# Will this change to a Trainium2 kernel pass its check?

The kernel runs 3 model parts in a row (bitnet, griffin, tinyllama) on the 8 cores of one Trainium2 chip. It is written with Tile and Bass and kept as a source tree under src/, which a build step joins into one file. The check builds it, runs it in the instruction-level simulator with the race detector on, and compares the outputs with a reference. The source before the change passes.

## The change

~~~diff
--- a/src/bitnet/ffn.py
+++ b/src/bitnet/ffn.py
@@ -2,6 +2,7 @@
 from src.bitnet.embed import take_half
 from src.bitnet.wo import own_outputs, project_own
 from src.common.base import AF, OP, P
+from src.common.gated import Job, run
 from src.common.linear import Output
 from src.common.stream import Weight
 def rest_weights(k, wg, wu):
@@ -13,43 +14,54 @@
     return Weight(tiles, 4)
 def clear_rests(k, gathered):
     k.nc.vector.memset(gathered[3][32:REST_AT], 0.0)
+def activate(r3):
+    def steps(s, job, ready):
+        nc, (a, b, c, mine) = s.k.nc, job.tiles
+        n = job.rows
+        s.wait(nc.scalar, *ready)
+        relu = s.signal(nc.scalar.activation(a[:n], job.gate_view, AF.Relu), "act")
+        s.wait(nc.scalar, relu)
+        square = s.signal(nc.scalar.activation(b[:n], a[:n], AF.Square), "act")
+        s.wait(nc.vector, *ready)
+        scaled = s.signal(nc.vector.tensor_tensor(c[:n], job.lift_view, r3[:n], op=OP.mult), "dve")
+        s.wait(nc.vector, square, scaled)
+        return s.signal(nc.vector.tensor_tensor(mine[:n], b[:n], c[:n], op=OP.mult), "dve")
+    return steps
+def make_job(k, i, gate, lift, sources, banks, views=None, rows=P):
+    tiles = [k.tile(name) for name in (*(f"b_h_{n}{i}" for n in "abc"), f"b_hid_mine{i}")]
+    job = Job(gate, lift, sources, tiles, banks)
+    job.gate_view, job.lift_view = views or (gate.view, lift.view)
+    job.rows = rows
+    return job
 def up(k, ex, gathered, chunks, rstd, wg, wu, wr):
     nc, sources = k.nc, model_chunks(chunks)
-    outputs = {}
-    def start(i):
-        for n, w in enumerate((wg, wu)):
-            outputs[i, n] = Output(k.arena.bank("gu")[:, 0:T], w, slice(i, 3 * P, 3))
-    def finish(i, rest):
-        for n in range(2):
-            outputs[i, n].add(k, rest, True)
-    def combine(i, gate, lift, rows):
-        names = [f"b_h_{n}{i}" for n in "abc"] + [f"b_hid_mine{i}"]
-        a, b, c, mine = (k.tile(name)[:rows] for name in names)
-        nc.scalar.activation(a, gate, AF.Relu)
-        nc.scalar.activation(b, a, AF.Square)
-        nc.vector.tensor_tensor(c, lift, r3[:rows], op=OP.mult)
-        nc.vector.tensor_tensor(mine, b, c, op=OP.mult)
-        return mine
-    last = Output(k.arena.bank("rest")[:REST_ROWS, 0:T], wr, slice(0, REST_ROWS))
-    last.add(k, sources[0], False)
-    start(0)
-    for n in range(2):
-        outputs[0, n].add(k, sources[0], False)
-    rest = sources[1] + sources[2]
+    def pair(i):
+        banks = [k.arena.bank("gu") for _ in range(2)]
+        return banks, [Output(bank[:, 0:T], w, slice(i, 3 * P, 3)) for bank, w in zip(banks, (wg, wu))]
+    bank = k.arena.bank("rest")
+    last = Output(bank[:REST_ROWS, 0:T], wr, slice(0, REST_ROWS))
+    banks0, first = pair(0)
+    for out in (last, *first):
+        out.add(k, sources[0], False)
+    left = sources[1] + sources[2]
     rstd.totals()
-    last.add(k, rest, True)
-    finish(0, rest)
-    r3 = rstd.spread()
-    lift = k.tile("b_h_d3")[:REST]
-    nc.scalar.copy(lift, last.view[REST_AT:REST_ROWS])
-    mine = combine(3, last.view[0:REST], lift, REST)
+    for out in (last, *first):
+        out.add(k, left, True)
+    r3, lift = rstd.spread(), k.tile("b_h_d3")
+    nc.scalar.copy(lift[:REST], last.view[REST_AT:REST_ROWS])
+    jobs = [
+        make_job(k, 3, last, None, None, [bank], (last.view[0:REST], lift[:REST]), REST),
+        make_job(k, 0, *first, None, banks0),
+    ]
+    for i in (1, 2):
+        banks, outputs = pair(i)
+        jobs.append(make_job(k, i, *outputs, sources[0] + left, banks))
+    run(k, "b_up", jobs, activate(r3))
+    mine = jobs[0].tiles[3][:REST]
     ex.gather(gathered[3][0:REST, 1:9, :], mine)
     ex.gather(gathered[3][REST_AT:REST_ROWS, 0:8, :], mine)
     for i in range(3):
-        if i:
-            start(i)
-            finish(i, sources[0] + rest)
-        ex.gather(gathered[i][:], combine(i, outputs[i, 0].view, outputs[i, 1].view, P))
+        ex.gather(gathered[i][:], jobs[1 + i].tiles[3][:])
 def down(k, chunks, weights, x1, done):
     y = []
     def finish(i):
--- a/src/bitnet/plan.py
+++ b/src/bitnet/plan.py
@@ -67,9 +67,9 @@
     *[(f"b_hidh{i}", [P, 8, HALF], BF, 5, 5) for i in THREE],
     ("b_hidh3", [P, 4, HALF], BF, 5, 5),
     *[(f"b_y{i}", [P, WIDTH[i]], BF, 5, 8) for i in THREE],
-    ("b_y_mine", [P, 3, 256], BF, 6, 8),
-    ("b_y_half", [P, 2, P], BF, 6, 8),
-    ("b_y_all", [P, 8, 3, 256], BF, 6, 13),
-    ("b_y_shared", [P, 8, 2, P], BF, 6, 13),
+    ("b_y_mine", [P, 3, 256], BF, 6, 12),
+    ("b_y_half", [P, 2, P], BF, 6, 12),
+    ("b_y_all", [P, 8, 3, 256], BF, 11, 13),
+    ("b_y_shared", [P, 8, 2, P], BF, 11, 13),
 ]
 
--- /dev/null
+++ b/src/common/gated.py
@@ -0,0 +1,18 @@
+from src.common.section import Section
+class Job:
+    def __init__(self, gate, lift, sources, tiles, banks):
+        self.gate, self.lift, self.sources, self.tiles, self.banks = gate, lift, sources, tiles, banks
+def run(k, name, jobs, activate):
+    with Section(k, name, ("pe", "act", "dve")) as s:
+        for job in jobs:
+            ready = []
+            if job.sources is not None:
+                job.gate.add(k, job.sources, True)
+                last = job.lift.add(k, job.sources, True)
+                ready = [s.signal(last, "pe")]
+            mark = activate(s, job, ready)
+            *scratch, result = job.tiles
+            s.finished(result, mark)
+            for tile in (*scratch, *job.banks):
+                s.finished(tile)
+
--- a/src/common/kernel.py
+++ b/src/common/kernel.py
@@ -15,7 +15,13 @@
 class Kernel:
     def __init__(self, tc, ins, outs, arena):
         self.tc, self.nc, self.ins, self.outs, self.arena = tc, tc.nc, ins, outs, arena
-        self.turn = 0
+        self.turn, self.sections, self.section_sems = 0, {}, {}
+    def section_semaphore(self, engine):
+        self.sections[engine] = n = self.sections.get(engine, 0) + 1
+        key = engine, n % 2
+        if key not in self.section_sems:
+            self.section_sems[key] = self.tc.alloc_semaphore(f"section_{engine}{n % 2}")
+        return self.section_sems[key]
     def tile(self, name):
         return self.arena.tile(name)
 
--- a/src/common/linear.py
+++ b/src/common/linear.py
@@ -6,8 +6,9 @@
         for n, (tile, moving) in enumerate(sources):
             stop = last and n == len(sources) - 1
             weights = self.weights(tile, self.columns)[: moving.shape[0]]
-            k.nc.tensor.matmul(self.view, weights, moving, start=not self.started, stop=stop, skip_group_check=self.shared)
+            inst = k.nc.tensor.matmul(self.view, weights, moving, start=not self.started, stop=stop, skip_group_check=self.shared)
             self.started = True
+        return inst
 def project(k, view, weights, columns, sources):
     Output(view, weights, columns).add(k, sources, True)
 def waves(k, outputs, chunks, early, done):
--- /dev/null
+++ b/src/common/section.py
@@ -0,0 +1,31 @@
+class Section:
+    def __init__(self, k, name, engines):
+        self.k, self.name = k, name
+        self.sems = {e: k.section_semaphore(e) for e in engines}
+        self.count = dict.fromkeys(engines, 0)
+        self.tiles = {}
+    def __enter__(self):
+        self.done = {}
+        self.guard = self.k.tc.tile_critical(name=self.name, done=self.done)
+        self.guard.__enter__()
+        return self
+    def signal(self, inst, engine) -> tuple[str, int]:
+        inst.then_inc(self.sems[engine], 1)
+        self.count[engine] += 1
+        return engine, self.count[engine]
+    def wait(self, on, *marks):
+        for engine, value in marks:
+            on.wait_ge(self.sems[engine], value)
+    def finished(self, tile, *marks):
+        for mark in marks or [(engine, None) for engine in self.sems]:
+            self.tiles.setdefault(mark, []).append(tile)
+    def __exit__(self, *error):
+        if error[0] is None:
+            for engine, total in self.count.items():
+                assert total, f"{self.name}: {engine} never signals"
+                ends = self.tiles.pop((engine, None), [])
+                self.tiles.setdefault((engine, total), []).extend(ends)
+            for (engine, value), tiles in sorted(self.tiles.items()):
+                self.done[self.sems[engine], value] = [t[:] for t in tiles]
+        return self.guard.__exit__(*error)
+
--- a/src/griffin/ffn.py
+++ b/src/griffin/ffn.py
@@ -1,4 +1,5 @@
 from src.common.base import AF, OP
+from src.common.gated import Job, run
 from src.common.linear import Output, waves
 from src.griffin.config import HIDDEN_COLUMNS, OWN_COLUMNS, T, chunk_sources
 def output_projection(k, ex, handover, chunks, weights, x):
@@ -11,28 +12,35 @@
     waves(k, outputs, chunk_sources(chunks), 1, done)
     handover.send_squares(ex)
     return x1
+def activate(r):
+    def steps(s, job, ready):
+        nc, (a, b, c, mine) = s.k.nc, job.tiles
+        s.wait(nc.vector, *ready)
+        gate = s.signal(nc.vector.tensor_tensor(a[:], job.gate.view, r[:], op=OP.mult), "dve")
+        lift = s.signal(nc.vector.tensor_tensor(c[:], job.lift.view, r[:], op=OP.mult), "dve")
+        s.wait(nc.scalar, gate)
+        gelu = s.signal(nc.scalar.activation(b[:], a[:], AF.Gelu_apprx_tanh), "act")
+        s.wait(nc.vector, gelu, lift)
+        return s.signal(nc.vector.tensor_tensor(mine[:], b[:], c[:], op=OP.mult), "dve")
+    return steps
 def up(k, ex, gathered, chunks, rstd, wg, wup):
-    nc, (first, rest) = k.nc, chunk_sources(chunks)
-    r, outputs = None, []
+    (first, rest), jobs = chunk_sources(chunks), []
     for i in range(4):
         bank = k.arena.bank("gu")
-        outputs.append([Output(bank[:, n * T : (n + 1) * T], w, HIDDEN_COLUMNS[i], fresh=n == 0) for n, w in enumerate((wg, wup))])
-        if i < 2:
-            for out in outputs[i]:
-                out.add(k, first, False)
+        outputs = [Output(bank[:, n * T : (n + 1) * T], w, HIDDEN_COLUMNS[i], fresh=n == 0) for n, w in enumerate((wg, wup))]
+        tiles = [k.tile(name) for name in (*(f"g_h_{n}{i}" for n in "abc"), f"g_hid_mine{i}")]
+        jobs.append(Job(*outputs, first + rest if i > 1 else None, tiles, [bank]))
+    for job in jobs[:2]:
+        for out in (job.gate, job.lift):
+            out.add(k, first, False)
     rstd.totals()
-    for i, (gate, lift) in enumerate(outputs):
-        left = rest if i < 2 else first + rest
-        gate.add(k, left, True)
-        lift.add(k, left, True)
-        r = r or rstd.spread()
-        a, b, c = (k.tile(f"g_h_{n}{i}") for n in "abc")
-        mine = k.tile(f"g_hid_mine{i}")
-        nc.vector.tensor_tensor(a[:], gate.view, r[:], op=OP.mult)
-        nc.scalar.activation(b[:], a[:], AF.Gelu_apprx_tanh)
-        nc.vector.tensor_tensor(c[:], lift.view, r[:], op=OP.mult)
-        nc.vector.tensor_tensor(mine[:], b[:], c[:], op=OP.mult)
-        ex.gather(gathered[i][:], mine[:])
+    for job in jobs[:2]:
+        for out in (job.gate, job.lift):
+            out.add(k, rest, True)
+    r = rstd.spread()
+    run(k, "g_up", jobs, activate(r))
+    for job, chunk in zip(jobs, gathered):
+        ex.gather(chunk[:], job.tiles[3][:])
 def down(k, chunks, weights, x1, done):
     y = k.tile("g_y")
     def finish(i):
--- a/src/schedule.py
+++ b/src/schedule.py
@@ -116,12 +116,12 @@
     return y, handover
 def griffin_layer(k, y0, handover):
     w = k.stream
-    x, out0 = [y0[i][:, 0:256] for i in range(2)], result.tiles(k)
+    x = [y0[i][:, 0:256] for i in range(2)]
     gathered = [k.tile(f"g_u{i}") for i in range(2)]
-    with exchange(k, [*gathered, *out0]) as ex:
+    with exchange(k, gathered) as ex:
         rstd = Rstd(k, "g_n1", handover.rows, GRIFFIN_D)
         own_u, side = branches.branches(k, ex, gathered, handover.chunks, rstd, w["g_wu"], w["g_wy"])
-        result.send(k, ex, out0, result.turn_output(k, y0))
+    out0 = result.turn_output(k, y0)
     w.window(6, gathered[1][:, 0, :])
     k.blocks = cache.query_blocks(k)
     gates.load_table(k, 0, AF.Exp)
@@ -145,17 +145,18 @@
     return y, kT, gathered, out0
 def tinyllama_layer(k, y1, gathered, kT, out0):
     w = k.stream
-    mixed, every = k.tile("t_mix"), k.tile("g_y_all")
+    mixed, every = k.tile("t_mix"), [*result.tiles(k), k.tile("g_y_all")]
     x = two.own_input(k, y1)
     out1 = gresult.turn_output(k, y1)
     half = tqkv.take_half(k, gathered)
-    with exchange(k, [mixed, every]) as ex:
-        gresult.send(k, ex, every, out1)
+    with exchange(k, [mixed, *every]) as ex:
+        result.send(k, ex, every[:2], out0)
+        gresult.send(k, ex, every[2], out1)
         ps = tqkv.project(k, half, w["t_wq"], w["t_wk"], w["t_wv"])
         qk, v = tqkv.scale_rows(k, *ps, tqkv.rstd(k, half))
         roped = tqkv.rotate(k, qk, k.tiny_tables)
         tattend.attend(k, ex, mixed, roped, v, k.blocks, kT, w)
-    store_on_first(k, [*result.stores(k, *out0), *gresult.stores(k, every)])
+    store_on_first(k, [*result.stores(k, *every[:2]), *gresult.stores(k, every[2])])
     two.output_projection(k, mixed, w["t_wo"], x)
 def run(tc, ins, outs):
     plan = [*consts.PLAN, *landed_plan(LANDED), *vectors.plan(15), *BITNET, *GRIFFIN, *TINYLLAMA]
~~~

## Review

The diff moves b_y_all and b_y_shared from phase 6 to phase 11 in src/bitnet/plan.py and moves their send from griffin_layer to tinyllama_layer. Which lines of src name b_y tiles, turn_output, exchange( and the arena's phase changes?

~~~text
$ grep -rnE 'b_y_|turn_output|exchange\(|\.phase|result\.(send|tiles|stores)|def tile\b|def bank\b|window\(' src
src/griffin/result.py:4:def turn_output(k, y):
src/schedule.py:52:    k.stream.window(0)
src/schedule.py:54:    k.stream.window(1)
src/schedule.py:57:    k.stream.window(2)
src/schedule.py:70:    with exchange(k, [raw]) as ex:
src/schedule.py:90:    with exchange(k, chunks) as ex:
src/schedule.py:95:    with exchange(k, handover.outs) as ex:
src/schedule.py:97:    w.window(3, handover.rows)
src/schedule.py:103:    with exchange(k, hidden, 5) as ex:
src/schedule.py:106:    w.window(4, hidden[2][:, 0, :])
src/schedule.py:108:    with exchange(k, handover.outs) as ex:
src/schedule.py:115:    w.window(5, handover.rows)
src/schedule.py:119:    x, out0 = [y0[i][:, 0:256] for i in range(2)], result.tiles(k)
src/schedule.py:121:    with exchange(k, [*gathered, *out0]) as ex:
src/schedule.py:124:        result.send(k, ex, out0, result.turn_output(k, y0))
src/schedule.py:125:    w.window(6, gathered[1][:, 0, :])
src/schedule.py:129:    with exchange(k, z) as ex:
src/schedule.py:132:    with exchange(k, handover.outs) as ex:
src/schedule.py:134:    w.window(7, handover.rows)
src/schedule.py:136:    with exchange(k, hidden) as ex:
src/schedule.py:140:    with exchange(k, [gathered]) as ex:
src/schedule.py:143:    w.window(8, gathered[:, 0, 0, :])
src/schedule.py:150:    out1 = gresult.turn_output(k, y1)
src/schedule.py:152:    with exchange(k, [mixed, every]) as ex:
src/schedule.py:153:        gresult.send(k, ex, every, out1)
src/schedule.py:158:    store_on_first(k, [*result.stores(k, *out0), *gresult.stores(k, every)])
src/common/arena.py:31:    def tile(self, name: str):
src/common/arena.py:34:    def bank(self, name: str, dtype=F32):
src/common/stream.py:37:    def window(self, n, after=None):
src/common/exchange.py:38:def exchange(k, outs, gathers=None):
src/common/kernel.py:19:    def tile(self, name):
src/tinyllama/wo.py:24:    with exchange(k, [every]) as ex:
src/bitnet/result.py:4:def turn_output(k, y):
src/bitnet/result.py:5:    mine, half = k.tile("b_y_mine"), k.tile("b_y_half")
src/bitnet/result.py:19:    return k.tile("b_y_all"), k.tile("b_y_shared")
src/bitnet/plan.py:70:    ("b_y_mine", [P, 3, 256], BF, 6, 8),
src/bitnet/plan.py:71:    ("b_y_half", [P, 2, P], BF, 6, 8),
src/bitnet/plan.py:72:    ("b_y_all", [P, 8, 3, 256], BF, 6, 13),
src/bitnet/plan.py:73:    ("b_y_shared", [P, 8, 2, P], BF, 6, 13),
~~~

The grep placed the b_y plans at src/bitnet/plan.py 70-73, turn_output at src/bitnet/result.py 4 and the exchange definition at src/common/exchange.py 38. What does turn_output write and what does send hand to the exchange, given that the diff splits the two across layers?

~~~text
$ cat -n src/bitnet/result.py | sed -n '1,40p'
1	from src.bitnet.config import HALF_TOKENS, TOKENS, TWO
2	from src.common.base import P
3	from src.common.transpose import evacuate, transpose
4	def turn_output(k, y):
5	    mine, half = k.tile("b_y_mine"), k.tile("b_y_half")
6	    k.nc.gpsimd.memset(mine[64:128, 2, :], 0.0)
7	    k.nc.gpsimd.memset(half[:, 1, :], 0.0)
8	    for t, (t0, n) in enumerate(TOKENS):
9	        ps = k.arena.half("y")
10	        for i in range(2):
11	            transpose(k, ps[:n, i * P : (i + 1) * P], y[i][:, t0 : t0 + n])
12	        evacuate(k, mine[:n, t, :].rearrange("t (p i) -> t i p", i=2), ps[:n, 0:TWO].rearrange("t (i p) -> t i p", i=2))
13	    for t, (t0, n) in enumerate(HALF_TOKENS):
14	        ps = k.arena.half("y")
15	        transpose(k, ps[:n, 0:P], y[2][:, t0 : t0 + n])
16	        evacuate(k, half[:n, t, :], ps[:n, 0:P])
17	    return mine, half
18	def tiles(k):
19	    return k.tile("b_y_all"), k.tile("b_y_shared")
20	def send(k, ex, outs, mine):
21	    for out, source in zip(outs, mine):
22	        k.nc.gpsimd.tensor_copy(out[:, 0], source[:])
23	        ex.to_first(out[:], [(lambda r, out=out: out[:, r], source[:])])
24	def stores(k, every, shared):
25	    out = k.outs[0]
26	    main = out[:, 0:2048].rearrange("t (r c) -> t r c", r=8)
27	    pairs = [(main[t0 : t0 + n], every[:n, :, t, :]) for t, (t0, n) in enumerate(TOKENS)]
28	    halves = out.rearrange("(b t) c -> b t c", b=2)[:, :, 2048:2560].rearrange("b t (a c) -> b t a c", a=4)
29	    for t, (t0, n) in enumerate(HALF_TOKENS):
30	        source = shared[:n, :, t, :].rearrange("p (a b) c -> p b a c", b=2)
31	        pairs += [(halves[b, t0 : t0 + n], source[:, b]) for b in range(2)]
32	    return pairs
~~~

The grep put the exchange function at src/common/exchange.py 38, and the diff changes its outs lists in src/schedule.py. How does the exchange order its gathers, its outs and its semaphores, and does it count how many gathers it holds?

~~~text
$ cat -n src/common/exchange.py | sed -n '1,60p'
1	from contextlib import contextmanager
2	from concourse.replica_groups import get_cc_xor_peer_info
3	from concourse import mybir
4	from src.common.base import GROUP, RANKS
5	GATHER = "R p c -> S p R c"
6	GATHER_TOKENS = "R p t c -> S p t R c"
7	GATHER_ROWS = "R p c -> S (R p) c"
8	class Exchange:
9	    def __init__(self, k, cc):
10	        self.k, self.cc, self.used = k, cc, 0
11	    def _next(self):
12	        self.used += 1
13	        return self.cc.sems[self.used - 1]
14	    def gather(self, dst, src, pattern=GATHER, **sizes):
15	        sem = self._next()
16	        inc = self.cc.remote_dma_broadcast_einops(dst, src, remote_sem=sem, repeat=pattern, sizes=sizes or None)
17	        self.cc.wait_inc(sem, inc, acquire=[dst])
18	    def to_first(self, whole, pairs):
19	        sem, pool = self._next(), [mybir.EngineType.Pool]
20	        for arm in self.k.tc.SwitchCoreId(pool):
21	            rank = arm.logical % RANKS
22	            if rank:
23	                to = get_cc_xor_peer_info(arm.logical, rank, node_id_4=arm.node_id_4)
24	                for slot, source in pairs:
25	                    self.cc.remote_dma(
26	                        slot(rank),
27	                        source,
28	                        remote_sem=sem,
29	                        pid=to.peer_pid,
30	                        routing_id=to.peer_routing_id,
31	                        dma_engine_mask=to.peer_dma_mask,
32	                    )
33	            else:
34	                peers = (get_cc_xor_peer_info(arm.logical + r, r, node_id_4=arm.node_id_4) for r in range(1, RANKS))
35	                engines = sum(bin(peer.peer_dma_mask).count("1") for peer in peers)
36	                self.cc.wait_inc(sem, engines * len(pairs), acquire=[whole])
37	@contextmanager
38	def exchange(k, outs, gathers=None):
39	    with k.tc.collective(replica_groups=GROUP, shared_outs=[o[:] for o in outs], sems=gathers or len(outs)) as cc:
40	        yield Exchange(k, cc)
~~~

Each to_first takes one of the exchange's semaphores, len(outs) of them where no gathers is given, and rank 0's arm alone calls wait_inc; result.py 20-23 keeps reading b_y_mine after turn_output. The diff also takes every gu bank ahead of run and moves b_y lifetimes. How does src/common/arena.py, named by the first grep, place tiles and banks, and does a bank or tile order itself after a previous holder?

~~~text
$ cat -n src/common/arena.py | sed -n '1,60p'
1	from src.common.base import BF, F32, P, size_of
2	LIMIT = 207 * 1024
3	class Entry:
4	    def __init__(self, name, shape, dtype, born, dies):
5	        self.name, self.shape, self.dtype, self.born, self.dies = name, list(shape), dtype, born, dies
6	        size = size_of(dtype)
7	        for n in shape[1:]:
8	            size *= n
9	        self.size = -(-size // 32) * 32
10	        self.offset = None
11	def place(entries: list[Entry], limit: int = LIMIT) -> int:
12	    top, done = 0, []
13	    for e in sorted(entries, key=lambda e: (-e.size, e.born, e.name)):
14	        spot = 0
15	        for other in sorted((o for o in done if o.born <= e.dies and e.born <= o.dies), key=lambda o: o.offset):
16	            if other.offset - spot >= e.size:
17	                break
18	            spot = max(spot, other.offset + other.size)
19	        e.offset = spot
20	        done.append(e)
21	        top = max(top, spot + e.size)
22	    assert top <= limit, f"SBUF plan needs {top} bytes a partition, {limit} are there"
23	    return top
24	class Arena:
25	    def __init__(self, sbuf, psum, entries: list[tuple]):
26	        self.sbuf, self.psum = sbuf, psum
27	        self.entries = {e[0]: Entry(*e) for e in entries}
28	        assert len(self.entries) == len(entries), "two entries of one name"
29	        self.top = place(list(self.entries.values()))
30	        self.count = 0
31	    def tile(self, name: str):
32	        e = self.entries.pop(name)
33	        return self.sbuf.tile(e.shape, e.dtype, name=name, tag=name, offset=e.offset)
34	    def bank(self, name: str, dtype=F32):
35	        self.count += 1
36	        return self.psum.tile([P, 512 if dtype == F32 else 1024], dtype, name=f"{name}_{self.count}", tag="bank")
37	    def half(self, name: str):
38	        return self.bank(name, BF)
39	def usage(entries) -> list[int]:
40	    return [sum(e.size for e in entries if e.born <= s <= e.dies) for s in range(14)]
~~~

The diff wraps run, which both up functions call, in tile_critical with a done map of semaphore counts. Which lines of lib/concourse define tile_critical and handle done, and is a tile left out of that map released at the end of the section?

~~~text
$ grep -rnE 'tile_critical|_critical|critical_' lib/concourse
(library or docs, not printed)
~~~

arena.py 31-36 gives tiles a fixed offset with inclusive phases (line 15) and one PSUM tag named bank; those lines do not show its depth or a wait on a former holder. Bitnet up now holds rest and six gu banks into run, with rstd.totals and rstd.spread taken between, so how many banks do these take, and when, in src/common/norms.py?

~~~text
$ cat -n src/common/norms.py | sed -n '1,60p'
1	from src.common.base import F32, OP, P, token_tiles
2	EPS = 1.0e-6
3	def rstd_columns(k, out, sums, width, power=0):
4	    nc, (n, count) = k.nc, out.shape
5	    nc.vector.tensor_scalar(out, sums, 1.0 / width, EPS, op0=OP.mult, op1=OP.add)
6	    nc.gpsimd.tensor_tensor(out, out, k.consts.powers[:n, power, 0:count], op=OP.pow)
7	def spread(k, out, columns, tokens, diagonal, ps=None):
8	    nc, tiles = k.nc, token_tiles(tokens)
9	    ps = k.arena.bank("spread") if ps is None else ps
10	    for t, (t0, n) in enumerate(tiles):
11	        nc.vector.tensor_scalar(diagonal[:n, t0 : t0 + n], k.consts.ident32[:n, :n], columns[:n, t : t + 1], None, op0=OP.mult)
12	    for t, (t0, n) in enumerate(tiles):
13	        nc.tensor.matmul(ps[:, t0 : t0 + n], k.consts.ones32[:n, :], diagonal[:n, t0 : t0 + n], start=True, stop=True)
14	    nc.scalar.copy(out, ps[:, 0:tokens])
15	def squares_row(k, row, squares):
16	    nc, total = k.nc, row.shape[1]
17	    full = [s for s in squares if s[0].shape[1] == total]
18	    ps = k.arena.bank("sq")
19	    for i, (view, weight) in enumerate(full):
20	        nc.tensor.matmul(ps[0:1, 0:total], weight, view, start=i == 0, stop=i == len(full) - 1)
21	    nc.vector.tensor_copy(row[:], ps[0:1, 0:total])
22	    for view, weight in squares[len(full) :]:
23	        ps, n = k.arena.bank("sq"), view.shape[1]
24	        nc.tensor.matmul(ps[0:1, 0:n], weight, view, start=True, stop=True)
25	        at = k.rank_dve.at(k.rank_dve.half * n, n)
26	        nc.vector.tensor_tensor(row[:, at], row[:, at], ps[0:1, 0:n], op=OP.add)
27	class Rstd:
28	    def __init__(self, k, prefix, rows, width, power=0):
29	        self.k, self.prefix, self.rows, self.width, self.power = k, prefix, rows, width, power
30	        self.tokens = rows.shape[1]
31	    def totals(self):
32	        k, tiles = self.k, token_tiles(self.tokens)
33	        self.bank = k.arena.bank("tot")
34	        ps = self.bank[:, 0:8]
35	        for t, (t0, n) in enumerate(tiles):
36	            k.nc.tensor.matmul(ps[:n, t : t + 1], self.rows[:, t0 : t0 + n], k.consts.ones8[:], start=True, stop=True)
37	        self.columns = k.tile(self.prefix + "_cols")
38	        for t, (t0, n) in enumerate(tiles):
39	            if n == P and t + 1 < len(tiles) and tiles[t + 1][1] == P:
40	                continue
41	            first = 0 if n == P else t
42	            rstd_columns(k, self.columns[:n, first : t + 1], ps[:n, first : t + 1], self.width, self.power)
43	    def spread(self):
44	        k = self.k
45	        out = k.tile(self.prefix + "_r")
46	        spread(k, out[:], self.columns, self.tokens, k.tile(self.prefix + "_diag"), self.bank[:, 64 : 64 + self.tokens])
47	        return out
48	def rstd_plan(prefix, tokens, born, dies):
49	    return [
50	        (prefix + "_cols", [P, 3], F32, born, born),
51	        (prefix + "_diag", [P, tokens], F32, born, born),
52	        (prefix + "_r", [P, tokens], F32, born, dies),
53	    ]
~~~

The grep for tile_critical pointed to its definition at line 849 of lib/concourse/tile_rust.pyi and to a data-dependency call at line 847. What does that stub state about entry waits, the done map and tiles it omits, for the sections that the diff opens in src/common/section.py?

~~~text
$ cat -n lib/concourse/tile_rust.pyi | sed -n '840,915p'
(library or docs, not printed)
~~~

Every bank in arena.py 34-36 shares the tag bank in the psum pool, and the diff now takes all six gu banks before run releases one. Which lines of src set that pool's depth, and which lines take banks or name the b_h, b_hid_mine, gu and rest tiles of the changed up functions?

~~~text
$ grep -rnE 'tile_pool|bufs|psum|\.bank\(|\.half\(|b_h_|b_hid|g_h_|g_hid|_y_all|memset|alloc_semaphore|tile_critical' src
src/griffin/gates.py:36:    outputs = [Output(k.arena.bank("ri")[:, 0:T], w, c) for w in (wr, wi) for c in OWN_COLUMNS]
src/griffin/result.py:7:        ps = k.arena.half("y")
src/griffin/plan.py:41:    *[(f"g_h_{n}{i}", [P, T], F32, 9, 9) for n in "abc" for i in FOUR],
src/griffin/plan.py:42:    *[(f"g_hid_mine{i}", [P, T], BF, 9, 10) for i in FOUR],
src/griffin/plan.py:43:    *[(f"g_hid{i}", [P, 8, T], BF, 9, 10) for i in FOUR],
src/griffin/plan.py:46:    ("g_y_all", [P, 8, 2, OWN], BF, 11, 13),
src/griffin/ffn.py:10:    outputs = [Output(k.arena.bank("go")[:, 0:T], weights, OWN_COLUMNS[i]) for i in range(2)]
src/griffin/ffn.py:18:        bank = k.arena.bank("gu")
src/griffin/ffn.py:29:        a, b, c = (k.tile(f"g_h_{n}{i}") for n in "abc")
src/griffin/ffn.py:30:        mine = k.tile(f"g_hid_mine{i}")
src/griffin/ffn.py:41:    outputs = [Output(k.arena.bank("gd")[:, 0:T], weights, OWN_COLUMNS[i]) for i in range(2)]
src/griffin/branches.py:15:    outputs = [Output(k.arena.bank("uy")[:, 0:T], w, OWN_COLUMNS[i]) for w in (wu, wy) for i in range(2)]
src/griffin/branches.py:18:        nc.gpsimd.memset(t[:, 0:3], 0.0)
src/schedule.py:101:    hidden = [k.tile(f"b_hid{i}") for i in range(4)]
src/schedule.py:135:    hidden = [k.tile(f"g_hid{i}") for i in range(4)]
src/schedule.py:148:    mixed, every = k.tile("t_mix"), k.tile("g_y_all")
src/schedule.py:162:    with tc.sbuf_pool(name="sbuf", bufs=1) as sbuf, tc.psum_pool(name="psum", bufs=8) as psum:
src/schedule.py:163:        k = Kernel(tc, ins, outs, Arena(sbuf, psum, plan))
src/common/arena.py:25:    def __init__(self, sbuf, psum, entries: list[tuple]):
src/common/arena.py:26:        self.sbuf, self.psum = sbuf, psum
src/common/arena.py:36:        return self.psum.tile([P, 512 if dtype == F32 else 1024], dtype, name=f"{name}_{self.count}", tag="bank")
src/common/arena.py:38:        return self.bank(name, BF)
src/common/stream.py:18:        self.sems = [k.tc.alloc_semaphore(f"stream{i}") for i in range(RING)]
src/common/stream.py:24:        with k.tc.tile_critical(name=f"load{self.count}", done={(sem, 16 * len(pairs)): [tile[:]]}):
src/common/consts.py:21:            nc.gpsimd.memset(tile[:], 1.0)
src/common/consts.py:23:        nc.gpsimd.memset(self.causal[:], 0.0)
src/common/consts.py:25:        nc.vector.memset(self.ones[:], 1.0)
src/common/consts.py:26:        nc.vector.memset(self.halves[:], 0.5)
src/common/consts.py:27:        nc.vector.memset(self.ones8[:], 1.0)
src/common/consts.py:28:        nc.vector.memset(self.ones32[:], 1.0)
src/common/consts.py:29:        nc.vector.memset(self.sign[0:64, :], -1.0)
src/common/consts.py:30:        nc.vector.memset(self.sign[64:128, :], 1.0)
src/common/consts.py:31:        nc.vector.memset(self.powers[:, 0, :], -0.5)
src/common/consts.py:32:        nc.vector.memset(self.powers[:, 1, :], -1.5)
src/common/vectors.py:25:        bank = k.arena.half("vec")
src/common/norms.py:9:    ps = k.arena.bank("spread") if ps is None else ps
src/common/norms.py:18:    ps = k.arena.bank("sq")
src/common/norms.py:23:        ps, n = k.arena.bank("sq"), view.shape[1]
src/common/norms.py:33:        self.bank = k.arena.bank("tot")
src/tinyllama/angles.py:12:    nc.vector.memset(ones[:], 1.0)
(88 lines in all)
~~~

The bank hazard counts out: norms.py 33 adds one bank and line 46 reuses it, so rest, tot and six gu banks make eight, the depth at schedule.py 162. Still open: tiles read in a section but absent from done (weights, chunks, r3, b_h_d3), a tile under several counts, semaphore reuse. Which docs pages explain done?

~~~text
$ grep -rnE 'done=|tile_critical' docs
(library or docs, not printed)
~~~

The grep pointed to docs/trainium-docs/programming-models/02-tile.md lines 118-160 for sections and done, with further caution at line 312 about DVE inputs in different quadrants. What do these lines rule for tiles absent from done, for one tile under several keys, for semaphore counts, and for intra-engine order in the body?

~~~text
$ cat -n docs/trainium-docs/programming-models/02-tile.md | sed -n '116,172p'
(library or docs, not printed)
~~~

For sections with done, 02-tile.md 153 orders a body instruction behind what was issued before on the tensors it uses; by 147 a tile with several keys counts as finished once every one is reached; by 160 omitting a tensor that the context writes keeps the drains; lines 157 and 161 deal with counts. Open: arena.py 15 lets b_y_all, now born in 11, share bytes with tiles dying in 10. Which plan entries live to 10 or later, and how large are they?

~~~text
$ grep -rnE ', 1[0-3]\)|LANDED =|LANDED\b.*\[|def landed_plan|def plan\(' src
src/griffin/plan.py:14:    *weight_plan("g_wd", 32, OWN, 4, 5, 10),
src/griffin/plan.py:34:    *[(f"g_x1_{i}", [P, T], F32, 8, 10) for i in TWO],
src/griffin/plan.py:42:    *[(f"g_hid_mine{i}", [P, T], BF, 9, 10) for i in FOUR],
src/griffin/plan.py:43:    *[(f"g_hid{i}", [P, 8, T], BF, 9, 10) for i in FOUR],
src/griffin/plan.py:44:    ("g_y", [P, 2, T], BF, 10, 12),
src/griffin/plan.py:45:    ("g_y_mine", [P, 2, OWN], BF, 11, 12),
src/griffin/plan.py:46:    ("g_y_all", [P, 8, 2, OWN], BF, 11, 13),
src/schedule.py:28:LANDED = {3: F32, 4: BF, 5: F32, 6: BF, 7: F32, 8: BF}
src/common/stream.py:5:def landed_plan(windows: dict):
src/common/vectors.py:3:def plan(rows: int) -> list[tuple]:
src/tinyllama/plan.py:5:    *weight_plan("t_wq", 16, 512, 2, 9, 11),
src/tinyllama/plan.py:6:    *weight_plan("t_wk", 16, 64, 1, 9, 11),
src/tinyllama/plan.py:7:    *weight_plan("t_wv", 16, 64, 1, 9, 11),
src/tinyllama/plan.py:8:    *weight_plan("t_wo", 16, OWN, 1, 10, 13),
src/tinyllama/plan.py:9:    *[(f"t_kp_raw_{i}", [P, 8, TILES * 64], BF, 8, 10) for i in range(3)],
src/tinyllama/plan.py:10:    *[(f"t_vp_raw_{i}", [P, 8, TILES * 64], BF, 10, 12) for i in range(3)],
src/tinyllama/plan.py:11:    *[(f"t_kp{i}", [P, 4, TILES, 2, 64], BF, 10, 10) for i in range(3)],
src/tinyllama/plan.py:12:    *[(f"t_vp{i}", [P, 4, TILES, 2, 64], BF, 11, 12) for i in range(3)],
src/tinyllama/plan.py:13:    ("t_kT", [P, PAIRS, KEYS], BF, 10, 12),
src/tinyllama/plan.py:15:    ("t_angle_bf", [MINE, 2, 64], F32, 4, 11),
src/tinyllama/plan.py:17:    ("t_q_block", [P, 13 * P], BF, 7, 12),
src/tinyllama/plan.py:18:    ("t_x_mine", [P, 4, SEQUENCES], BF, 10, 11),
src/tinyllama/plan.py:19:    ("t_x", [P, 8, 4, SEQUENCES], BF, 10, 11),
src/tinyllama/plan.py:20:    ("t_x_half", [P, 8, 4, MINE], BF, 11, 11),
src/tinyllama/plan.py:21:    ("t_sq", [P, 8, 2, MINE], BF, 11, 11),
src/tinyllama/plan.py:22:    ("t_rstd", [MINE, 2], F32, 11, 11),
src/tinyllama/plan.py:23:    ("t_qk", [MINE, 9, 64], F32, 11, 11),
src/tinyllama/plan.py:24:    ("t_rope_a", [MINE, 9, 64], F32, 11, 11),
src/tinyllama/plan.py:25:    ("t_rope_b", [MINE, 9, 64], F32, 11, 11),
src/tinyllama/plan.py:26:    ("t_roped", [MINE, 9, 2, 64], BF, 11, 11),
src/tinyllama/plan.py:27:    ("t_v_new", [MINE, 64], BF, 11, 12),
src/tinyllama/plan.py:28:    ("t_v_row", [1, MINE, 64], BF, 11, 12),
src/tinyllama/plan.py:29:    *[(f"t_p{i}", [P, KEYS], BF, 12, 12) for i in range(2)],
src/tinyllama/plan.py:30:    *[(f"t_stat{i}", [P, 7], F32, 12, 12) for i in range(2)],
src/tinyllama/plan.py:31:    ("t_pT", [P, TILES, 192], BF, 12, 12),
src/tinyllama/plan.py:32:    ("t_pT_new", [1, 192], BF, 12, 12),
src/tinyllama/plan.py:33:    ("t_mix_mine", [P, 4, MINE], BF, 12, 12),
src/tinyllama/plan.py:34:    ("t_mix", [P, 8, 4, MINE], BF, 11, 13),
src/tinyllama/plan.py:35:    ("t_mix_both", [P, 4, 4, 2, MINE], BF, 13, 13),
src/tinyllama/plan.py:36:    ("t_x_tokens", [SEQUENCES, OWN], F32, 11, 13),
(44 lines in all)
~~~

Plan entries reaching 10 or later show tinyllama's inputs g_y (10-12), t_x (10-11) and t_kT (10-12) overlapping b_y_all's phases, so they cannot share its bytes. Open is whether 2048 bytes more in 11 and 12 still fits line 2 of arena.py: which constants size the entries of phases 11 and 12, and which lines carry phase-0 entries?

~~~text
$ grep -rnE '^(T|TILES|KEYS|PAIRS|MINE|OWN|SEQUENCES|TOKENS|REST|REST_AT|REST_ROWS|HALF|WIDTH|P|RING|TWO|THREE|FOUR|T, .*|[A-Z_]+, [A-Z_, ]+) =|def (weight|landed)_plan|return \[.*for |, 0, (9|1[0-3])\)|b_h_|b_hid|, 13\)' src
src/griffin/config.py:2:T = 256
src/griffin/config.py:4:OWN = 256
src/griffin/config.py:6:TOKENS = token_tiles(T)
src/griffin/config.py:10:    return [[(len(chunks) * r + i, chunk[:, r, :]) for r in range(8)] for i, chunk in enumerate(chunks)]
src/griffin/result.py:17:    return [(out[t0 : t0 + n], every[:n, :, t, :]) for t, (t0, n) in enumerate(TOKENS)]
src/griffin/plan.py:5:TWO, FOUR = range(2), range(4)
src/griffin/plan.py:46:    ("g_y_all", [P, 8, 2, OWN], BF, 11, 13),
src/schedule.py:101:    hidden = [k.tile(f"b_hid{i}") for i in range(4)]
src/common/base.py:4:AF, OP = mybir.ActivationFunctionType, mybir.AluOpType
src/common/base.py:7:P = 128
src/common/base.py:12:    return [(t, min(P, count - t)) for t in range(0, count, P)]
src/common/arena.py:40:    return [sum(e.size for e in entries if e.born <= s <= e.dies) for s in range(14)]
src/common/stream.py:2:RING = 40
src/common/stream.py:3:def weight_plan(name, tiles, columns, parts, born, dies):
src/common/stream.py:4:    return [(f"{name}_{i}", [P, n, columns], BF, born, dies) for i, (_, n) in enumerate(cut(tiles, parts))]
src/common/stream.py:5:def landed_plan(windows: dict):
src/common/stream.py:6:    return [(f"landed{n}", [1, 8], dtype, 0, 99) for n, dtype in windows.items()]
src/common/stream.py:9:    return [(first, min(step, tiles - first)) for first in range(0, tiles, step)]
src/common/stream.py:49:    return [part(first, n) for first, n in cut(views[0][1].shape[1], parts)]
src/common/stream.py:58:        return [part(first, n) for first, n in cut(ranks, parts)]
src/tinyllama/config.py:1:SEQUENCES = 48
src/tinyllama/config.py:2:MINE = 24
src/tinyllama/config.py:3:PAIRS = 12
src/tinyllama/config.py:7:TILES = 5
src/tinyllama/config.py:8:KEYS = PAST + 1
src/tinyllama/config.py:10:OWN = 256
src/tinyllama/plan.py:8:    *weight_plan("t_wo", 16, OWN, 1, 10, 13),
src/tinyllama/plan.py:34:    ("t_mix", [P, 8, 4, MINE], BF, 11, 13),
src/tinyllama/plan.py:35:    ("t_mix_both", [P, 4, 4, 2, MINE], BF, 13, 13),
src/tinyllama/plan.py:36:    ("t_x_tokens", [SEQUENCES, OWN], F32, 11, 13),
src/tinyllama/plan.py:37:    ("t_y", [SEQUENCES, OWN], BF, 13, 13),
src/tinyllama/plan.py:38:    ("t_y_all", [SEQUENCES, 8, OWN], BF, 12, 13),
src/tinyllama/weights.py:8:        return [lambda tile, first=first: [(tile[:], view[:, first : first + step])] for first in range(0, 2 * PAIRS, step)]
src/build.py:152:        return [x.decode() for x in lines]
src/bitnet/config.py:2:T = 320
src/bitnet/config.py:3:HALF = 160
src/bitnet/config.py:5:TILES = 20
src/bitnet/config.py:9:TOKENS = token_tiles(T)
src/bitnet/config.py:11:OWN = 384
src/bitnet/config.py:13:REST = 48
(65 lines in all)
~~~

The grep gave TILES 5, PAIRS 12 and OWN 256 for the tinyllama plan. Phase 11 holds t_vp_raw at 15360 bytes and t_vp at 15360, t_wq at 16384, b_y_all at 12288 and b_y_shared at 4096, against a limit of 211968. The complete placement was not seen, so fit stays open. Does the changed kernel pass its check?

## Verdict

1. The change puts the gating of both up stages, with the matmuls of two jobs in each, in raw sections and sends the bitnet result in tinyllama_layer. Before, those instructions of the up stages stood outside any section.
2. Section order: with done, 02-tile.md 153 orders a body instruction after earlier work on the tensors that it touches. In the diff, ACT's square waits for relu, DVE's product waits for square and scaled, and gelu waits for gate. The pe mark follows the last lift matmul; that it covers the gate matmuls too is likely, by PE order.
3. Tiles absent from done (weights, chunks, r3, b_h_d3) are read in the body; since the context writes r3 and b_h_d3, by 02-tile.md 160 the drains stay, with a warning, so a later overwrite likely waits.
4. Counts: each section has two pe marks and alternates semaphores, so b_up and g_up share none.
5. Banks, the weightiest risk: rest 1, gu 6 and tot 1 (norms.py 33, reused at 46) make 8, the depth at schedule.py 162. No bank of the section needs another's slot.
6. Exchange: four outs give four semaphores (exchange.py 39); result.send takes two. The old two outs served gresult.send and attend, so two likely suffice for them. In to_first rank 0's arm alone calls wait_inc; the arms of the other ranks send.
7. Memory: b_y_mine and b_y_half live to 12. g_y and t_kT live to 12, t_x to 11, so b_y_all cannot cover them (arena.py 15). Phases 9 and 10 lose 16384 bytes and gain 2048; 11 and 12 gain 2048. Fit is open but likely.

Forecast: passes.

## The check

~~~text
tile_stack_bitnet_griffin_tinyllama.py: 43 modules, 1660 lines
Relative error of output 0 in the simulator: 5.557e-03
Relative error of output 1 in the simulator: 7.025e-03
Relative error of output 2 in the simulator: 7.030e-03
1 passed
~~~

## What the pass rests on

The check passed with errors from 5.557e-03 to 7.030e-03, so it leaves no hazard firing in this run. In the diff, jobs with sources get a pe mark, for which ACT and DVE wait in bitnet's activate and DVE in griffin's. Which lines of src/bitnet/ffn.py read those banks, and with how many matmuls and jobs ahead of each read?

~~~text
$ cat -n src/bitnet/ffn.py | sed -n '1,66p'
1	from src.bitnet.config import OWN_HIDDEN, REST, REST_AT, REST_ROWS, T, hidden_chunks, model_chunks
2	from src.bitnet.embed import take_half
3	from src.bitnet.wo import own_outputs, project_own
4	from src.common.base import AF, OP, P
5	from src.common.gated import Job, run
6	from src.common.linear import Output
7	from src.common.stream import Weight
8	def rest_weights(k, wg, wu):
9	    tiles = [k.tile(f"b_wr_{i}") for i in range(5)]
10	    for tile, gate, lift in zip(tiles, wg.tiles, wu.tiles):
11	        k.nc.gpsimd.memset(tile[:, :, REST:REST_AT], 0.0)
12	        for at, source in ((0, gate), (REST_AT, lift)):
13	            k.nc.gpsimd.tensor_copy(tile[:, :, at : at + REST], source[:, :, OWN_HIDDEN - REST :])
14	    return Weight(tiles, 4)
15	def clear_rests(k, gathered):
16	    k.nc.vector.memset(gathered[3][32:REST_AT], 0.0)
17	def activate(r3):
18	    def steps(s, job, ready):
19	        nc, (a, b, c, mine) = s.k.nc, job.tiles
20	        n = job.rows
21	        s.wait(nc.scalar, *ready)
22	        relu = s.signal(nc.scalar.activation(a[:n], job.gate_view, AF.Relu), "act")
23	        s.wait(nc.scalar, relu)
24	        square = s.signal(nc.scalar.activation(b[:n], a[:n], AF.Square), "act")
25	        s.wait(nc.vector, *ready)
26	        scaled = s.signal(nc.vector.tensor_tensor(c[:n], job.lift_view, r3[:n], op=OP.mult), "dve")
27	        s.wait(nc.vector, square, scaled)
28	        return s.signal(nc.vector.tensor_tensor(mine[:n], b[:n], c[:n], op=OP.mult), "dve")
29	    return steps
30	def make_job(k, i, gate, lift, sources, banks, views=None, rows=P):
31	    tiles = [k.tile(name) for name in (*(f"b_h_{n}{i}" for n in "abc"), f"b_hid_mine{i}")]
32	    job = Job(gate, lift, sources, tiles, banks)
33	    job.gate_view, job.lift_view = views or (gate.view, lift.view)
34	    job.rows = rows
35	    return job
36	def up(k, ex, gathered, chunks, rstd, wg, wu, wr):
37	    nc, sources = k.nc, model_chunks(chunks)
38	    def pair(i):
39	        banks = [k.arena.bank("gu") for _ in range(2)]
40	        return banks, [Output(bank[:, 0:T], w, slice(i, 3 * P, 3)) for bank, w in zip(banks, (wg, wu))]
41	    bank = k.arena.bank("rest")
42	    last = Output(bank[:REST_ROWS, 0:T], wr, slice(0, REST_ROWS))
43	    banks0, first = pair(0)
44	    for out in (last, *first):
45	        out.add(k, sources[0], False)
46	    left = sources[1] + sources[2]
47	    rstd.totals()
48	    for out in (last, *first):
49	        out.add(k, left, True)
50	    r3, lift = rstd.spread(), k.tile("b_h_d3")
51	    nc.scalar.copy(lift[:REST], last.view[REST_AT:REST_ROWS])
52	    jobs = [
53	        make_job(k, 3, last, None, None, [bank], (last.view[0:REST], lift[:REST]), REST),
54	        make_job(k, 0, *first, None, banks0),
55	    ]
56	    for i in (1, 2):
57	        banks, outputs = pair(i)
58	        jobs.append(make_job(k, i, *outputs, sources[0] + left, banks))
59	    run(k, "b_up", jobs, activate(r3))
60	    mine = jobs[0].tiles[3][:REST]
61	    ex.gather(gathered[3][0:REST, 1:9, :], mine)
62	    ex.gather(gathered[3][REST_AT:REST_ROWS, 0:8, :], mine)
63	    for i in range(3):
64	        ex.gather(gathered[i][:], jobs[1 + i].tiles[3][:])
65	def down(k, chunks, weights, x1, done):
66	    y = []
~~~

The diff gives run in src/common/gated.py, where ready carries the pe mark into activate. Which exact lines of that file signal the mark and pass it on, so that the wait alone can be taken away while the semaphore count promised in done stays true?

~~~text
$ cat -n src/common/gated.py | sed -n '1,18p'
1	from src.common.section import Section
2	class Job:
3	    def __init__(self, gate, lift, sources, tiles, banks):
4	        self.gate, self.lift, self.sources, self.tiles, self.banks = gate, lift, sources, tiles, banks
5	def run(k, name, jobs, activate):
6	    with Section(k, name, ("pe", "act", "dve")) as s:
7	        for job in jobs:
8	            ready = []
9	            if job.sources is not None:
10	                job.gate.add(k, job.sources, True)
11	                last = job.lift.add(k, job.sources, True)
12	                ready = [s.signal(last, "pe")]
13	            mark = activate(s, job, ready)
14	            *scratch, result = job.tiles
15	            s.finished(result, mark)
16	            for tile in (*scratch, *job.banks):
17	                s.finished(tile)
~~~

The lines of gated.py 10-13 show the pe mark taken after the lift matmuls and passed on; ffn.py 25-26 show DVE waiting for it before it multiplies job.lift_view. Lines 56-58 give jobs 1 and 2 fresh gu banks that the section's own matmuls fill. What does the check report once DVE alone no longer waits for that mark?

In b_up, line 25 of src/bitnet/ffn.py is the wait by which DVE holds its read of job.lift_view until PE has filled that gu bank for jobs 1 and 2. Tile adds no waits between instructions of a section, so nothing else orders that read after the matmuls. Without it DVE likely comes to job 1 after two short jobs, while PE is still in the gate matmuls of job 1, and reads a bank whose bytes still belong to the former holder of the slot.

~~~diff
--- a/src/bitnet/ffn.py
+++ b/src/bitnet/ffn.py
@@ -22,7 +22,6 @@
         relu = s.signal(nc.scalar.activation(a[:n], job.gate_view, AF.Relu), "act")
         s.wait(nc.scalar, relu)
         square = s.signal(nc.scalar.activation(b[:n], a[:n], AF.Square), "act")
-        s.wait(nc.vector, *ready)
         scaled = s.signal(nc.vector.tensor_tensor(c[:n], job.lift_view, r3[:n], op=OP.mult), "dve")
         s.wait(nc.vector, square, scaled)
         return s.signal(nc.vector.tensor_tensor(mine[:n], b[:n], c[:n], op=OP.mult), "dve")
~~~

The build succeeds and the run stops with a bad read: the simulator's read check names a gu bank read by the DVE multiply at line 25 of src/bitnet/ffn.py, before any lift matmul wrote it.

~~~text
tile_stack_bitnet_griffin_tinyllama.py: 43 modules, 1659 lines
E   concourse.bass_interp.WorkerFailure: Worker process crashed during simulation: 1 (exit code 1), 2 (exit code 1), 3 (exit code 1), 4 (exit code 1), 5 (exit code 1), 6 (exit code 1), 7 (exit code 1), 8 (exit code 1)
E   Worker 1 raised RuntimeError: Attempt to read data for psum tensor gu_56_1097 (id: 56) accessed memory that's potentially conflicting with
E     - spread_13_472 (debug: Some(OpDebugInfo(OpDebugInfoData { op_name: None, tensorizer_id: None, filename: Some("tile_stack_bitnet_griffin_tinyllama.py"), lineno: Some(266), bass_funcname: Some("common_arena__Arena.bank"), kernel_name: Some("test_tile_stack_bitnet_griffin_tinyllama:timed_kernel"), 
E     - mix_40_756 (debug: Some(OpDebugInfo(OpDebugInfoData { op_name: None, tensorizer_id: None, filename: Some("tile_stack_bitnet_griffin_tinyllama.py"), lineno: Some(266), bass_funcname: Some("common_arena__Arena.bank"), kernel_name: Some("test_tile_stack_bitnet_griffin_tinyllama:timed_kernel"), 
E     - sq_48_887 (debug: Some(OpDebugInfo(OpDebugInfoData { op_name: None, tensorizer_id: None, filename: Some("tile_stack_bitnet_griffin_tinyllama.py"), lineno: Some(266), bass_funcname: Some("common_arena__Arena.bank"), kernel_name: Some("test_tile_stack_bitnet_griffin_tinyllama:timed_kernel"), 
E    [len(self.mem_ids) = 114]
E   caused by RuntimeError: in instruction I-1168: OpDebugInfo(OpDebugInfoData { op_name: None, tensorizer_id: None, filename: Some("tile_stack_bitnet_griffin_tinyllama.py"), lineno: Some(879), bass_funcname: Some("bitnet_ffn__activate.<locals>.steps"), kernel_name: Some("test_tile_stack_bitnet_griffin_tinyllama:timed_kernel"), 
E   (The other workers' errors are in this exception's `raised`, and on stderr.)
1 failed
~~~

## Why

In src/common/gated.py, run signals the pe semaphore on the last lift matmul of each job that has sources, and line 25 of src/bitnet/ffn.py makes DVE wait for that mark before it multiplies job.lift_view. By 02-tile.md, Tile puts no waits among the instructions of a tile_critical body. The change as given passed; with that line alone removed, worker 1 stopped in activate on a read of gu_56_1097, potentially conflicting with spread_13, mix_40 and sq_48. The message does not name the reading engine, and the runs do not isolate ACT's wait, griffin's wait, the eight banks, the exchange semaphores or the b_y placement. In these runs the check passed where DVE's reads of the gu banks were ordered behind the matmuls that fill them, and failed where b_up lacked DVE's wait for those matmuls.

Read before the verdict: src/bitnet/result.py:1-40, src/common/exchange.py:1-60, src/common/arena.py:1-60, src/common/norms.py:1-60, lib/concourse/tile_rust.pyi:840-915, docs/trainium-docs/programming-models/02-tile.md:116-172.
